# Will this change to a Trainium2 kernel pass its check?

The kernel runs 3 model parts in a row (nomic, lumina, bloom560) on the 8 cores of one Trainium2 chip. It is written with Tile and Bass and kept as a source tree under src/, which a build step joins into one file. The check builds it, runs it in the instruction-level simulator with the race detector on, and compares the outputs with a reference. The source before the change passes.

## The change

~~~diff
--- a/src/nomic/ffn.py
+++ b/src/nomic/ffn.py
@@ -33,31 +33,29 @@
         out.append((ps, core.pe.by(core.last_matmul)))
     return out
 def sibling(core, exchange, ready):
-    t = core.t
+    t, marks = core.t, []
     core.stream.need(core.nc.tensor, "n_wd")
     ready.wait(core.nc.tensor)
-    marks = []
     for j, (ps, done) in enumerate(_down(core, SIB, MAIN, 0, True)):
         marks.append(copy_out(core, j, t["n_part_main"][:, HALF * j:HALF * (j + 1)], ps, done))
         core.banks.slot[j].give(marks[-1])
-    main = exchange.post("n_rs_main", lambda r: [(r ^ 1, t["n_rs_main"][:, :], t["n_part_main"][:, :])], marks)
-    marks = []
-    core.n_rests = _down(core, RESTS, 2 * REST, 2, True)
+    return exchange.post("n_rs_main", lambda r: [(r ^ 1, t["n_rs_main"][:, :], t["n_part_main"][:, :])], marks)
+def rests(core):
+    t, marks = core.t, []
+    core.n_rests = _down(core, RESTS, 2 * REST, 0, True)
     for j, (ps, done) in enumerate(core.n_rests):
         marks.append(copy_out(core, j, t["n_part_rest"][REST:2 * REST, HALF * j:HALF * (j + 1)], ps[REST:2 * REST, :], done))
-    rest = exchange.post("n_rs_rest", lambda r: [(r ^ 1, t["n_rs_rest"][:, :], t["n_part_rest"][REST:2 * REST, :])], marks)
-    return main, rest
-def own(core, main_came, rest_came):
-    t, pe, c = core.t, core.nc.tensor, core.c
-    mains = _down(core, OWN, MAIN, 0, False)
-    out = []
-    for rows, halves, came, name in ((MAIN, mains, main_came, "main"), (REST, core.n_rests, rest_came, "rest")):
-        came.wait(pe)
-        for j, (ps, _) in enumerate(halves):
-            cols = slice(HALF * j, HALF * (j + 1))
-            ident = c["ident"][0:rows, 0:rows]
-            pairs = [(ident, t[f"n_x1_{name}"][0:rows, cols]), (ident, t[f"n_rs_{name}"][0:rows, cols])]
-            accumulate(core, ps[0:rows, :], pairs, start=False, skip_group_check=name == "rest")
-        out.append(([ps[0:rows, :] for ps, _ in halves], core.pe.by(core.last_matmul)))
-    return out
+    return marks
+def share_rests(core, exchange, marks):
+    t = core.t
+    return exchange.post("n_rs_rest", lambda r: [(r ^ 1, t["n_rs_rest"][:, :], t["n_part_rest"][REST:2 * REST, :])], marks)
+def own(core, name, came):
+    t, pe, rows = core.t, core.nc.tensor, MAIN if name == "main" else REST
+    halves = _down(core, OWN, MAIN, 2, False) if name == "main" else core.n_rests
+    came.wait(pe)
+    for j, (ps, _) in enumerate(halves):
+        cols, ident = slice(HALF * j, HALF * (j + 1)), core.c["ident"][0:rows, 0:rows]
+        pairs = [(ident, t[f"n_x1_{name}"][0:rows, cols]), (ident, t[f"n_rs_{name}"][0:rows, cols])]
+        accumulate(core, ps[0:rows, :], pairs, start=False, skip_group_check=name == "rest")
+    return [ps[0:rows, :] for ps, _ in halves], core.pe.by(core.last_matmul)
 
--- a/src/nomic/finish.py
+++ b/src/nomic/finish.py
@@ -11,7 +11,7 @@
         cols = slice(HALF * j, HALF * (j + 1))
         mark = core.dve.by(v.scalar_tensor_tensor(mid[0:rows, cols], halves[j], mo.mean(rows), t["n_rows"][0:rows, 2, cols],
                                                   core.alu.subtract, core.alu.mult))
-        core.banks.slot[2 * n + j].give(mark)
+        core.banks.slot[2 - 2 * n + j].give(mark)
     mark.wait(v)
     inv.wait(v)
     return core.dve.by(v.scalar_tensor_tensor(y[0:rows, :], mid[0:rows, :], mo.inv(rows), t["n_rows"][0:rows, 3, :],
--- a/src/nomic/flow.py
+++ b/src/nomic/flow.py
@@ -106,20 +106,23 @@
     fold = l_fold.Fold(core, mod_came)
     hid = n_ffn.hidden(core, marks, came, fold.between)
     b_cache.load_keys(core, [core.pe.mark()])
-    main_came, rest_came = n_ffn.sibling(core, exchange, hid)
+    main_came = n_ffn.sibling(core, exchange, hid)
     core.pin_table()
     x1.wait(pe)
-    main, rest = n_ffn.own(core, main_came, rest_came)
-    fed = core.pe.mark()
-    y_main = n_fin.normalize(core, 0, MAIN, "main", *main)
+    y_main = n_fin.normalize(core, 0, MAIN, "main", *n_ffn.own(core, "main", main_came))
     l_fold.gate_rows(core, 0)
     xn = l_hand.normalize(core, y_main)
+    rests = n_ffn.rests(core)
+    own = l_hand.turn(core, (core.banks.slot[4], core.banks.slot[6]), xn)
+    near, far = l_hand.share(core, exchange, own)
+    rest_came = n_ffn.share_rests(core, exchange, rests)
     l_fold.biases(core, False)
-    own = l_hand.turn(core, (core.banks.slot[4], core.banks.slot[0]), xn)
-    near, far = l_hand.share(core, exchange, own)
     l_fold.biases(core, True)
     l_fold.gate_rows(core, 1)
+    rest = n_ffn.own(core, "rest", rest_came)
+    fed = core.pe.mark()
     y_rest = n_fin.normalize(core, 1, REST, "rest", *rest)
+    rest_came.left.wait(v)
     lefts = [main_came.left, rest_came.left, *(m.left for m in arrived)]
     core.l_padded = l_att.surround(core, exchange, [*core.now(), *lefts])
     y_came = n_fin.gather(core, exchange, [y_main, y_rest, *far])
--- a/src/nomic/plan.py
+++ b/src/nomic/plan.py
@@ -50,10 +50,10 @@
     f.take("n_xhat_rest", [REST, D], BF16)
     h = Region(core, F2, P, (N_FFN, N_FFN))
     h.take("n_silu", [128, 2, UNIT], BF16)
-    m = Region(core, h.at, P, (N_FIN, N_FIN))
-    m.take("n_mid_main", [128, D], F32)
-    m.take("n_mid_rest", [REST, D], F32)
-    h.take("n_hidT", [128, FT, UNIT], BF16)
+    h.take("n_hidT", [128, FT, UNIT], BF16, (N_FFN, N_FIN))
     h.take("n_part_main", [128, D], BF16, (N_FFN, N_FIN))
     h.take("n_part_rest", [2 * REST, D], BF16, (N_FFN, N_FIN))
+    h.life = (N_FIN, N_FIN)
+    h.take("n_mid_main", [128, D], F32)
+    h.take("n_mid_rest", [REST, D], F32)
 
~~~

## Review

The change splits the rest rows off from the main rows in src/nomic/ffn.py, swaps bank slots in src/nomic/finish.py and moves tiles in src/nomic/plan.py. What do the unchanged lines of src/nomic/ffn.py show about the way _down takes bank slots?

~~~text
$ cat -n src/nomic/ffn.py | sed -n '1,65p'
1	from src.common.glu import copy_out, first_tiles, tile
2	from src.common.mm import accumulate
3	from src.common.sems import Ring, Slot
4	from src.nomic.config import BLOCK, D, FT, KD, MAIN, REST, UNIT
5	HALF = D // 2
6	FIRST = 4
7	OWN, SIB, RESTS = slice(0, MAIN), slice(MAIN, 2 * MAIN), slice(2 * MAIN, UNIT)
8	def _tile(core, m):
9	    t, dests = core.t, []
10	    for first, n, at in ((0, MAIN, 0), (MAIN, REST, 2 * MAIN)):
11	        cols = t["n_hidT"][:, m, at:at + 2 * n].rearrange("p (i j) -> p i j", j=n)
12	        dests.append((cols, lambda view, a=first, n=n: view.rearrange("p (i j) -> p i j", j=BLOCK)[:, :, a:a + n]))
13	    cols = slice(128 * m, 128 * (m + 1))
14	    return [*([t[name][:, k, cols] for k in range(KD)] for name in ("n_wg", "n_wu")), dests]
15	def hidden(core, ready, came, between):
16	    t, pe = core.t, core.nc.tensor
17	    core.stream.need(pe, "n_wg", "n_wu")
18	    core.glu_banks = core.banks.ring(4, 5, 6, 7)
19	    silu = Ring(Slot(t["n_silu"][:, i, :]) for i in range(2))
20	    parts = [(marks, [t["n_x1T"][:, s, k, :] for k in range(KD)], BLOCK, range(FIRST)) for s, marks in enumerate((ready, (came,)))]
21	    mark = first_tiles(core, core.banks.ring(4, 5, 6, 7, 0, 1, 2, 3), [_tile(core, m) for m in range(FIRST)], parts, silu)
22	    rhs = [t["n_x1T"][:, :, k, :] for k in range(KD)]
23	    for m in range(FIRST, FT):
24	        mark = tile(core, *_tile(core, m)[:2], rhs, UNIT, silu, _tile(core, m)[2])
25	        between(m)
26	    return mark
27	def _down(core, which, rows, first, close):
28	    t, pe, out = core.t, core.nc.tensor, []
29	    for j in range(2):
30	        cols = slice(HALF * j, HALF * (j + 1))
31	        ps = core.banks.slot[first + j].take(pe)[0:rows, 0:HALF]
32	        accumulate(core, ps, [(t["n_hidT"][:, k, which], t["n_wd"][:, k, cols]) for k in range(FT)], stop=close)
33	        out.append((ps, core.pe.by(core.last_matmul)))
34	    return out
35	def sibling(core, exchange, ready):
36	    t = core.t
37	    core.stream.need(core.nc.tensor, "n_wd")
38	    ready.wait(core.nc.tensor)
39	    marks = []
40	    for j, (ps, done) in enumerate(_down(core, SIB, MAIN, 0, True)):
41	        marks.append(copy_out(core, j, t["n_part_main"][:, HALF * j:HALF * (j + 1)], ps, done))
42	        core.banks.slot[j].give(marks[-1])
43	    main = exchange.post("n_rs_main", lambda r: [(r ^ 1, t["n_rs_main"][:, :], t["n_part_main"][:, :])], marks)
44	    marks = []
45	    core.n_rests = _down(core, RESTS, 2 * REST, 2, True)
46	    for j, (ps, done) in enumerate(core.n_rests):
47	        marks.append(copy_out(core, j, t["n_part_rest"][REST:2 * REST, HALF * j:HALF * (j + 1)], ps[REST:2 * REST, :], done))
48	    rest = exchange.post("n_rs_rest", lambda r: [(r ^ 1, t["n_rs_rest"][:, :], t["n_part_rest"][REST:2 * REST, :])], marks)
49	    return main, rest
50	def own(core, main_came, rest_came):
51	    t, pe, c = core.t, core.nc.tensor, core.c
52	    mains = _down(core, OWN, MAIN, 0, False)
53	    out = []
54	    for rows, halves, came, name in ((MAIN, mains, main_came, "main"), (REST, core.n_rests, rest_came, "rest")):
55	        came.wait(pe)
56	        for j, (ps, _) in enumerate(halves):
57	            cols = slice(HALF * j, HALF * (j + 1))
58	            ident = c["ident"][0:rows, 0:rows]
59	            pairs = [(ident, t[f"n_x1_{name}"][0:rows, cols]), (ident, t[f"n_rs_{name}"][0:rows, cols])]
60	            accumulate(core, ps[0:rows, :], pairs, start=False, skip_group_check=name == "rest")
61	        out.append(([ps[0:rows, :] for ps, _ in halves], core.pe.by(core.last_matmul)))
62	    return out
~~~

In src/nomic/ffn.py, _down takes slot[first + j] on PE at line 31; the new rests takes slots 0 and 1 and the new own main takes slots 2 and 3. What order of phases, and which orders between exchanges, does src/nomic/flow.py set around these functions?

~~~text
$ cat -n src/nomic/flow.py | sed -n '70,149p'
70	            att.lend(4, 6)
71	        if i > 3:
72	            single.wait(pe)
73	            core.padded.wait(pe)
74	            next(maxima)()
75	        n_qkv.value(core, vring, next(tiles))
76	    turned = rope.flush()
77	    for kt in tiles:
78	        n_qkv.value(core, vring, kt)
79	        next(maxima)()
80	    turned.wait(pe)
81	    came.left.wait(v)
82	    att.spread_pair("n_pair")
83	    att.take((0, 2), (4, 5, 6), 7)
84	    free = [*core.now(), came.left]
85	    n_in.up(core, free)
86	    l_in.modulation(core)
87	    small(core)
88	    att.open()
89	    core.act.mark().wait(pe)
90	    att.run()
91	    arrived = n_att.send(core, exchange, att.scaled)
92	    core.stream.quiet(arrived[-1])
93	    n_in.down(core, free)
94	    tiles = n_out.begin(core, arrived)
95	    core.params.turn(core.banks.slot[4])
96	    core.params.ready.wait(act)
97	    scond = l_mod.condition(core)
98	    core.pin_table()
99	    l_prep.turn(core, core.banks.ring(5, 6), core.dve.mark())
100	    tiles = n_out.project(core, tiles, arrived)
101	    l_mod.matvec(core, range(5), scond)
102	    marks = n_out.normalize(core, tiles)
103	    came = n_out.send(core, exchange, marks)
104	    mod_came = l_mod.share(core, exchange, l_mod.matvec(core, range(5, 9), scond))
105	    x1 = n_out.natural(core)
106	    fold = l_fold.Fold(core, mod_came)
107	    hid = n_ffn.hidden(core, marks, came, fold.between)
108	    b_cache.load_keys(core, [core.pe.mark()])
109	    main_came, rest_came = n_ffn.sibling(core, exchange, hid)
110	    core.pin_table()
111	    x1.wait(pe)
112	    main, rest = n_ffn.own(core, main_came, rest_came)
113	    fed = core.pe.mark()
114	    y_main = n_fin.normalize(core, 0, MAIN, "main", *main)
115	    l_fold.gate_rows(core, 0)
116	    xn = l_hand.normalize(core, y_main)
117	    l_fold.biases(core, False)
118	    own = l_hand.turn(core, (core.banks.slot[4], core.banks.slot[0]), xn)
119	    near, far = l_hand.share(core, exchange, own)
120	    l_fold.biases(core, True)
121	    l_fold.gate_rows(core, 1)
122	    y_rest = n_fin.normalize(core, 1, REST, "rest", *rest)
123	    lefts = [main_came.left, rest_came.left, *(m.left for m in arrived)]
124	    core.l_padded = l_att.surround(core, exchange, [*core.now(), *lefts])
125	    y_came = n_fin.gather(core, exchange, [y_main, y_rest, *far])
126	    core.l_units = l_ffn.Units(core)
127	    banks = core.banks.ring(0, 1, 2, 3)
128	    core.kt_ready = [b_cache.turn(core, banks, two) for two in range(8)][-2:]
129	    core.stream.hold(*far)
130	    core.l_units.load(7, [fed, *lefts])
131	    l_in.out_projection(core, core.kt_ready)
132	    core.l_units.load(2, [*core.kt_ready, *lefts])
133	    return own, near, far, y_came
~~~

In src/nomic/ffn.py, the old RESTS accumulators stayed in slots 2 and 3 from line 45 until the rest normalize in src/nomic/finish.py gave them back. Where does src/nomic/plan.py place n_hidT, the part tiles and the mid tiles, and which phases do their lives name?

~~~text
$ cat -n src/nomic/plan.py | sed -n '1,80p'
1	from src.common.arena import Region
2	from src.common.core import BF16, F32
3	from src.common.layout import A, F1, F2, P, P_FOLDED, P_MOD, W, WO
4	from src.common.norms import Moments
5	from src.common.stages import L_OUT, N_ATT, N_FFN, N_FIN, N_OUT, N_PREP, N_QKV
6	from src.nomic.config import BLOCK, D, FT, HEADS, KD, OWN, REST, T, UNIT
7	def place(core):
8	    w = Region(core, W, A, (N_PREP, N_FFN))
9	    w.take("n_wqkv", [128, 3, KD, 64 * HEADS], BF16, (N_PREP, N_QKV))
10	    w.take("n_wo", [128, KD, D], BF16, (N_PREP, N_OUT))
11	    w.take("n_wg", [128, KD, FT * 128], BF16)
12	    Region(core, P_FOLDED, P_MOD, (N_PREP, N_QKV)).take("n_wB", [128, KD, 128], BF16)
13	    s = Region(core, w.at, A, (N_QKV, N_ATT))
14	    s.take("n_KA", [128, T], BF16)
15	    s.take("n_QA", [128, OWN], BF16)
16	    core.t["n_att_at"] = s
17	    u = Region(core, WO, F2, (N_ATT, N_FFN))
18	    u.take("n_wu", [128, KD, FT * 128], BF16)
19	    u.take("n_wd", [128, FT, D], BF16)
20	    a = Region(core, A, F1, (N_PREP, N_FIN))
21	    a.take("n_rows", [128, 4, D], BF16)
22	    a.take("n_x_main", [128, D], BF16, (N_PREP, N_OUT))
23	    a.take("n_x_rest", [REST, D], BF16, (N_PREP, N_OUT))
24	    core.t["n_mo"] = [Moments(a, f"n_mo{i}", 2) for i in range(2)]
25	    a.take("n_mixT", [128, KD, BLOCK], BF16, (N_ATT, N_OUT))
26	    a.take("n_mixA", [128, OWN], BF16, (N_ATT, N_OUT))
27	    a.take("n_mixB", [64, OWN], BF16, (N_ATT, N_OUT))
28	    a.take("n_x1_main", [128, D], BF16, (N_OUT, N_FIN))
29	    a.take("n_x1_rest", [REST, D], BF16, (N_OUT, N_FIN))
30	    a.take("n_x1T", [128, 2, KD, BLOCK], BF16, (N_OUT, N_FFN))
31	    a.take("n_rs_main", [128, D], BF16, (N_FFN, N_FIN))
32	    a.take("n_rs_rest", [REST, D], BF16, (N_FFN, N_FIN))
33	    e = Region(core, F1, F2 + 1024, (N_PREP, N_QKV))
34	    e.take("n_xT", [128, 2, KD, OWN], BF16)
35	    e.take("n_tabT", [128, 2, T], BF16)
36	    core.t["n_rope_at"] = Region(core, e.at, e.at + 4608, (N_QKV, N_QKV))
37	    e.take("n_x_nat", [128, 10, D + 256], BF16, (N_PREP, N_PREP))
38	    e.at += 1024 + 2560
39	    e.take("n_cs", [128, 2, 10, 32], BF16, (N_PREP, N_PREP))
40	    k = Region(core, F2 + 1024, P, (N_PREP, N_ATT))
41	    k.take("n_KT", [128, HEADS, T], BF16)
42	    k.take("n_QT", [128, HEADS, OWN], BF16)
43	    k.take("n_V", [128, T // 128, HEADS, 128], BF16)
44	    core.t["n_sums_at"] = Region(core, k.at, P, (N_QKV, N_ATT))
45	    f = Region(core, F1, WO, (N_FIN, L_OUT))
46	    f.take("n_y_main", [128, D], BF16)
47	    f.take("n_y_rest", [REST, D], BF16)
48	    f.life = (N_OUT, N_OUT)
49	    f.take("n_xhat_main", [128, D], BF16)
50	    f.take("n_xhat_rest", [REST, D], BF16)
51	    h = Region(core, F2, P, (N_FFN, N_FFN))
52	    h.take("n_silu", [128, 2, UNIT], BF16)
53	    m = Region(core, h.at, P, (N_FIN, N_FIN))
54	    m.take("n_mid_main", [128, D], F32)
55	    m.take("n_mid_rest", [REST, D], F32)
56	    h.take("n_hidT", [128, FT, UNIT], BF16)
57	    h.take("n_part_main", [128, D], BF16, (N_FFN, N_FIN))
58	    h.take("n_part_rest", [2 * REST, D], BF16, (N_FFN, N_FIN))
~~~

src/nomic/plan.py ends n_wd at N_FFN (lines 17 to 19), yet rests would read it later; open hazards are n_wd bytes, moved mid tiles, slots 0 to 3, 4 and 6, exchange counts, and PE or DVE order. Which regions over the whole of src/ are placed, and which ones begin or end at F2, P, WO or F1?

~~~text
$ grep -rnE 'Region\(|_place\(|core\.place\(|alloc_sbuf' src
src/bloom/plan.py:7:    Region(core, KEYS, F1, (L_QKV, B_ATT)).take("b_KT", [128, B, PAST], BF16)
src/bloom/plan.py:8:    Region(core, P, P + 16384, (L_ATT, B_ATT)).take("b_V", [128, B, 2, 256], BF16)
src/bloom/plan.py:9:    Region(core, WO, WO + 18432, (N_FIN, N_FIN)).take("b_K", [128, B, 2, 256], BF16)
src/bloom/plan.py:10:    Region(core, P_WORK, P_WORK + 6144, (L_FFN, END)).take("b_wqkv", [128, 3, KD, 128], BF16)
src/bloom/plan.py:11:    a = Region(core, P_WORK + 9216, S, (L_FFN, END))
src/bloom/plan.py:16:    Region(core, F1, WO, (L_FFN, END)).take("b_wd", [128, FT, D], BF16)
src/bloom/plan.py:17:    c = Region(core, F2 + 6144 + 3072 + 6528, P, (L_FFN, END))
src/bloom/plan.py:48:    e = Region(core, F2 + 6144, F2 + 15744, (B_FFN, END))
src/schedule.py:32:    region = Region(core, LOW, W, (N_PREP, END))
src/common/arena.py:16:        self.tensors.append(self.nc.alloc_sbuf_tensor_at(name, shape, dtype, offset=offset))
src/common/arena.py:22:        t = self.core.place(name, shape, dtype, self.at, life or self.life)
src/common/consts.py:43:    staged = _load(core, Region(core, STAGING, STAGING + 2560, (N_PREP, N_PREP)), "const", narrow, core.stream)
src/nomic/plan.py:8:    w = Region(core, W, A, (N_PREP, N_FFN))
src/nomic/plan.py:12:    Region(core, P_FOLDED, P_MOD, (N_PREP, N_QKV)).take("n_wB", [128, KD, 128], BF16)
src/nomic/plan.py:13:    s = Region(core, w.at, A, (N_QKV, N_ATT))
src/nomic/plan.py:17:    u = Region(core, WO, F2, (N_ATT, N_FFN))
src/nomic/plan.py:20:    a = Region(core, A, F1, (N_PREP, N_FIN))
src/nomic/plan.py:33:    e = Region(core, F1, F2 + 1024, (N_PREP, N_QKV))
src/nomic/plan.py:36:    core.t["n_rope_at"] = Region(core, e.at, e.at + 4608, (N_QKV, N_QKV))
src/nomic/plan.py:40:    k = Region(core, F2 + 1024, P, (N_PREP, N_ATT))
src/nomic/plan.py:44:    core.t["n_sums_at"] = Region(core, k.at, P, (N_QKV, N_ATT))
src/nomic/plan.py:45:    f = Region(core, F1, WO, (N_FIN, L_OUT))
src/nomic/plan.py:51:    h = Region(core, F2, P, (N_FFN, N_FFN))
src/nomic/plan.py:53:    m = Region(core, h.at, P, (N_FIN, N_FIN))
src/lumina/plan.py:8:    w = Region(core, W, W + 9 * 6144, (L_QKV, L_FFN))
src/lumina/plan.py:11:    w = Region(core, FFN_STATE + 18432, F2, (L_FFN, L_FFN))
src/lumina/plan.py:14:    Region(core, WO, F2, (L_QKV, L_OUT)).take("l_wo", [128, KD, D], BF16)
src/lumina/plan.py:15:    Region(core, P, P_FOLDED, (N_PREP, N_FFN)).take("l_wraw", [128, 3, KD, 64 * HEADS], BF16)
src/lumina/plan.py:16:    Region(core, P_FOLDED, P_MOD, (N_FFN, L_QKV)).take("l_wf", [128, KX, 3 * 64 * HEADS], BF16)
src/lumina/plan.py:17:    Region(core, P_MOD, P_TABLES, (N_PREP, N_OUT)).take("l_wmod", [128, KD, MODS * 128], BF16)
src/lumina/plan.py:19:    e = Region(core, P_TABLES, S, (N_PREP, N_ATT))
src/lumina/plan.py:21:    Region(core, P_TABLES, S, (N_FFN, L_ATT)).take("l_m2", [128, D], BF16)
src/lumina/plan.py:25:    Region(core, P_WORK, S, (N_FFN, N_FFN)).take("l_fold", [128, 2, 3, 64 * HEADS], F32)
src/lumina/plan.py:26:    Region(core, P_WORK, S, (N_FIN, N_FIN)).take("l_xn", [128, D // 2], BF16)
src/lumina/plan.py:27:    Region(core, P_MOD, P_WORK, (N_FIN, L_QKV)).take("l_xnT", [128, 8, KX, BLOCK], BF16)
src/lumina/plan.py:28:    core.t["l_rope_at"] = Region(core, P_WORK, P_TABLES, (L_QKV, L_QKV))
src/lumina/plan.py:29:    core.t["l_att_at"] = Region(core, P_WORK, P_WORK + 12800, (L_ATT, L_ATT))
src/lumina/plan.py:30:    o = Region(core, P_WORK, P_WORK + 10400, (L_OUT, L_OUT))
src/lumina/plan.py:33:    Region(core, o.at, S, (L_FIN, L_FIN)).take("l_gated_y", [128, 512], F32)
src/lumina/plan.py:35:    e = Region(core, P + 16384, P_WORK, (L_OUT, L_FIN))
(47 lines in all)
~~~

The region search left sizes of tiles unknown, and src/nomic/plan.py line 56 shapes n_hidT by FT and UNIT. What are the values of MAIN, REST, BLOCK, UNIT, FT, D, KD and the stage names, and how does src/common/layout.py set F2, WO and P?

~~~text
$ grep -rnE '(MAIN|REST|BLOCK|UNIT|FT|KD|D|OWN|N_FIN|N_FFN|N_OUT|N_ATT|L_[A-Z]+).* = ' src
src/bloom/config.py:1:B, D, FF, E, PAST = 16, 1024, 4096, 64, 512
src/bloom/config.py:2:KD = D // 128
src/bloom/config.py:3:FT = FF // 8 // 128
src/bloom/config.py:8:SHARDS = {
src/common/stages.py:1:(N_PREP, N_QKV, N_ATT, N_OUT, N_FFN, N_FIN, L_QKV, L_ATT, L_OUT, L_FFN, L_FIN, B_ATT, B_FFN, END) = range(14)
src/common/layout.py:1:LOW, W, A, F1, WO, F2, P, S, END = 16512, 26624, 70400, 101248, 109568, 146432, 169728, 226304, 229368
src/common/layout.py:2:P_FOLDED = P + 13824
src/common/layout.py:3:P_MOD = P_FOLDED + 6912
src/nomic/config.py:1:T, D, FF, E = 1280, 768, 3072, 64
src/nomic/config.py:2:KD = D // 128
src/nomic/config.py:3:HEADS = 3
src/nomic/config.py:4:MAIN, REST = 128, 32
src/nomic/config.py:5:BLOCK = MAIN + REST
src/nomic/config.py:6:OWN = 4 * BLOCK
src/nomic/config.py:7:UNIT = 2 * BLOCK
src/nomic/config.py:8:FT = FF // 2 // 128
src/nomic/config.py:13:SHARDS = {
src/nomic/ffn.py:7:OWN, SIB, RESTS = slice(0, MAIN), slice(MAIN, 2 * MAIN), slice(2 * MAIN, UNIT)
src/build.py:155:LOADED = {}
src/build.py:162:        LOADED[name] = Module(name)
src/lumina/config.py:1:T, D, FF, E = 1024, 1536, 4096, 64
src/lumina/config.py:2:KD, KX = D // 128, D // 256
src/lumina/config.py:3:HEADS = 3
src/lumina/config.py:4:BLOCK, PAIR = 128, 256
src/lumina/config.py:6:UNIT = 512
src/lumina/config.py:7:FT = FF // 2 // 128
src/lumina/config.py:9:MODS = 9
src/lumina/config.py:12:SHARDS = {
~~~

src/common/layout.py and src/nomic/config.py give n_wu 18432 bytes from WO 109568 and n_wd 18432 bytes from 128000 to F2 146432; the region of b_K in N_FIN ends at 128000. Which lumina tiles lie in F2 to P, or in n_wd bytes, and in which stages?

~~~text
$ cat -n src/lumina/plan.py | sed -n '1,70p'
1	from src.common.arena import Region
2	from src.common.core import BF16, F32
3	from src.common.layout import END, F1, F2, FFN_STATE, KEYS, P, P_FOLDED, P_MOD, P_TABLES, P_WORK, S, W, WO
4	from src.common.norms import Moments
5	from src.common.stages import L_ATT, L_FFN, L_FIN, L_OUT, L_QKV, N_ATT, N_FFN, N_FIN, N_OUT, N_PREP, N_QKV
6	from src.lumina.config import BLOCK, D, EARLY, FT, HEADS, KD, KX, MODS, NEXT, PAIR, T
7	def place(core, low):
8	    w = Region(core, W, W + 9 * 6144, (L_QKV, L_FFN))
9	    for i in range(9):
10	        w.take(f"l_kept{i}" if i < 2 else f"l_unit{i - 2}", [128, 3072], BF16)
11	    w = Region(core, FFN_STATE + 18432, F2, (L_FFN, L_FFN))
12	    for i in range(7, 10):
13	        w.take(f"l_unit{i}", [128, 3072], BF16)
14	    Region(core, WO, F2, (L_QKV, L_OUT)).take("l_wo", [128, KD, D], BF16)
15	    Region(core, P, P_FOLDED, (N_PREP, N_FFN)).take("l_wraw", [128, 3, KD, 64 * HEADS], BF16)
16	    Region(core, P_FOLDED, P_MOD, (N_FFN, L_QKV)).take("l_wf", [128, KX, 3 * 64 * HEADS], BF16)
17	    Region(core, P_MOD, P_TABLES, (N_PREP, N_OUT)).take("l_wmod", [128, KD, MODS * 128], BF16)
18	    low.take("l_cs", [128, 2, T // 128, 32], BF16)
19	    e = Region(core, P_TABLES, S, (N_PREP, N_ATT))
20	    e.take("l_nat", [128, T // 128, 256], BF16)
21	    Region(core, P_TABLES, S, (N_FFN, L_ATT)).take("l_m2", [128, D], BF16)
22	    e.life = (N_QKV, L_QKV)
23	    e.take("l_tabT", [128, 2, T], BF16)
24	    low.take("l_m5", [128, D], BF16)
25	    Region(core, P_WORK, S, (N_FFN, N_FFN)).take("l_fold", [128, 2, 3, 64 * HEADS], F32)
26	    Region(core, P_WORK, S, (N_FIN, N_FIN)).take("l_xn", [128, D // 2], BF16)
27	    Region(core, P_MOD, P_WORK, (N_FIN, L_QKV)).take("l_xnT", [128, 8, KX, BLOCK], BF16)
28	    core.t["l_rope_at"] = Region(core, P_WORK, P_TABLES, (L_QKV, L_QKV))
29	    core.t["l_att_at"] = Region(core, P_WORK, P_WORK + 12800, (L_ATT, L_ATT))
30	    o = Region(core, P_WORK, P_WORK + 10400, (L_OUT, L_OUT))
31	    o.take("l_xn2", [128, D], BF16)
32	    o.at += 3072
33	    Region(core, o.at, S, (L_FIN, L_FIN)).take("l_gated_y", [128, 512], F32)
34	    o.take("l_h2T_own", [128, KD, BLOCK], BF16, (L_OUT, L_FFN))
35	    e = Region(core, P + 16384, P_WORK, (L_OUT, L_FIN))
36	    e.take("l_h2b", [128, KD, NEXT], BF16)
37	    e.take("l_x2b", [128, 8, NEXT], F32)
38	    e.take("l_bparts", [128, 1024], BF16)
39	    e.take("b_oparts", [128, 1024], BF16)
40	    e.take("l_x2b_own", [128, 8, NEXT], F32)
41	    e.take("l_h2b_own", [128, KD, NEXT], BF16)
42	    e.life = (L_FFN, L_FIN)
43	    e.take("l_hidb", [128, EARLY, NEXT], BF16)
44	    e.take("l_silu", [128, 2, PAIR + NEXT], BF16)
45	    core.t["spare"] = e
46	    s = Region(core, S, END, (N_PREP, L_FIN))
47	    s.take("l_scond", [128, KD], BF16)
48	    s.take("l_modc", [128, MODS], F32)
49	    s.take("l_modT", [128, 8, MODS], F32)
50	    s.take("l_plus", [128, 2, KD], F32)
51	    s.take("l_modb", [128, 8 * MODS], BF16)
52	    s.take("l_bias", [128, 2, 3], F32)
53	    s.take("l_vbias", [1, 64 * HEADS], BF16)
54	    s.take("l_ones", [1, 128], BF16)
55	    core.t["l_mo"] = [Moments(s, f"l_mo{i}", 4) for i in range(2)]
56	    core.t["small"] = s
57	    a = Region(core, F2, P, (L_QKV, L_ATT))
58	    a.take("l_KT", [128, HEADS, T], BF16)
59	    a.take("l_QT", [128, HEADS, T], BF16)
60	    a.take("l_V", [128, T // 128, HEADS, 128], BF16)
61	    a.life = (L_ATT, L_OUT)
62	    a.take("l_mixA", [128, T], BF16)
63	    a.take("l_mixB", [64, T], BF16)
64	    Region(core, F1 + 3072, WO, (L_QKV, L_OUT)).take("l_mixT", [128, KD, BLOCK], BF16)
65	    Region(core, F1 + 6144, WO, (L_QKV, L_ATT)).take("l_QA", [128, T], BF16)
66	    Region(core, W + 9 * 6144, KEYS, (L_QKV, L_ATT)).take("l_KA", [128, T], BF16)
67	    b = Region(core, F2, P, (L_OUT, L_FIN))
68	    b.take("l_x2", [128, D], F32)
69	    b.life = (L_OUT, L_FFN)
70	    b.take("l_h2T", [128, KD, BLOCK], BF16)
~~~

The change waits rest_came.left on DVE, and share_rests posts after l_hand.share. How are exchange.post, its semaphores and the mark named left defined over src/, and which file holds them?

~~~text
$ grep -rnE 'def post|class .*xchange|\.left\b|exchange\.|def now|fed\b|def pin_table' src
src/bloom/flow.py:20:    core.stream.hold(came.left)
src/bloom/out.py:16:    return exchange.post("b_oparts", parts_to_all(t["b_oparts"], B), [mark])
src/bloom/out.py:53:    return exchange.post("b_parts", to_first(lambda r: t["b_parts"][B * r:B * (r + 1), :], t["b_parts"][0:B, :]), [mark])
src/schedule.py:43:        exchange.emit()
src/common/core.py:26:    def now(self):
src/common/core.py:37:    def pin_table(self):
src/common/stream.py:22:        self.hold(*posts, *(p.left for p in posts))
src/common/exchange.py:16:        self.count, self.left, self.after, self.only = count, left, after, only
src/common/exchange.py:25:        self.mark.left = Mark(left, left.n)
src/common/exchange.py:51:            pool.remote_dma_fused(batch, local_sem=self.left.sem)
src/common/exchange.py:53:            pool.sem_inc(self.left.sem, max(self.own))
src/common/exchange.py:65:class Exchange:
src/common/exchange.py:68:    def post(self, name, moves, after=(), only=None, left=None):
src/common/exchange.py:79:        counts = {id(p.left): p.left for p in self.items if isinstance(p, Post)}
src/nomic/flow.py:81:    came.left.wait(v)
src/nomic/flow.py:84:    free = [*core.now(), came.left]
src/nomic/flow.py:113:    fed = core.pe.mark()
src/nomic/flow.py:123:    lefts = [main_came.left, rest_came.left, *(m.left for m in arrived)]
src/nomic/flow.py:130:    core.l_units.load(7, [fed, *lefts])
src/nomic/finish.py:25:    return exchange.post("n_y0", moves, marks)
src/nomic/attention.py:25:    return [exchange.post("n_mix_b", single, [scaled[1]]), exchange.post("n_mix_a0", pair(range(2)), [scaled[3]]),
src/nomic/attention.py:26:            exchange.post("n_mix_a1", pair(range(2, 4), slice(0, 64)), [scaled[4]]),
src/nomic/attention.py:27:            exchange.post("n_mix_a2", pair(range(2, 4), slice(64, 128)), [scaled[5]])]
src/nomic/ffn.py:43:    main = exchange.post("n_rs_main", lambda r: [(r ^ 1, t["n_rs_main"][:, :], t["n_part_main"][:, :])], marks)
src/nomic/ffn.py:48:    rest = exchange.post("n_rs_rest", lambda r: [(r ^ 1, t["n_rs_rest"][:, :], t["n_part_rest"][REST:2 * REST, :])], marks)
src/nomic/out_proj.py:69:    return exchange.post("n_x1T", lambda r: [(r ^ 1, t["n_x1T"][:, 1, :, :], t["n_x1T"][:, 0, :, :])], marks[-2:])
src/nomic/prep.py:31:    return exchange.post("n_xT", lambda r: [(r ^ 1, xT[:, 1, :, :], xT[:, 0, :, :])], marks)
src/lumina/handover.py:26:    near = exchange.post("l_xnT_pair", moves((1,)), ready), exchange.post("l_xnT_near", moves((2, 3)), ready)
src/lumina/handover.py:27:    far = exchange.post("l_xnT_far", moves((4, 5)), [near[1].left]), exchange.post("l_xnT_last", moves((6, 7)))
src/lumina/flow.py:75:    free = [*core.now(), y_came.left]
src/lumina/mod.py:20:    return exchange.post("l_mod", moves, [mark])
src/lumina/finish.py:25:    core.stored.setdefault(f"l_y1{store}", []).append(exchange.post(f"l_y1{q}", moves, [mark], FAR, "l_y1"))
src/lumina/attention.py:6:        after = [exchange.chore(lambda pool, view=view, value=value: pool.memset(view, value), after)]
src/lumina/attention.py:22:    return [exchange.post("l_mix_b", single, [scaled[1]]), exchange.post("l_mix_far", pair(range(4, 8)), [scaled[3]]),
src/lumina/attention.py:23:            exchange.post("l_mix_near0", pair(range(4), slice(0, 64)), [scaled[4]]),
src/lumina/attention.py:24:            exchange.post("l_mix_near1", pair(range(4), slice(64, 128)), [scaled[5]])]
src/lumina/ffn.py:74:    return exchange.post("l_bparts", parts_to_all(t["l_bparts"], NEXT), [mark])
src/lumina/ffn.py:96:    return q, cols, exchange.post(f"l_rs{q}", lambda r: [(r ^ 1, t["l_rs"][:, cols], t["l_part"][:, cols])], [mark], NEAR, "l_rs")
src/lumina/out_proj.py:32:        m.left.wait(core.nc.scalar)
src/lumina/out_proj.py:65:    came = exchange.post("l_h2T", lambda r: [(r ^ 1, t["l_h2T"][:, :, :], t["l_h2T_own"][:, :, :])], last)
(42 lines in all)
~~~

src/lumina/handover.py line 27 chains far after near's left. How do Post, left counts, the receive semaphores and the emit order in src/common/exchange.py work?

~~~text
$ cat -n src/common/exchange.py | sed -n '1,80p'
1	from concourse import bass
2	from src.common.sems import Mark
3	from src.common.topology import RANKS, address, die, engine_masks, rank_of
4	ROWS = 4
5	def _ones(masks):
6	    return sum(bin(m).count("1") for m in masks)
7	def _start(ap):
8	    return ap.start_partition() if str(ap.space).endswith("SB") or "SBUF" in str(ap.space) else 0
9	def _pieces(dst, src, engine, engines):
10	    at = (_start(dst) or _start(src)) // ROWS
11	    runs = sorted(range(engine, src.shape[0] // ROWS, engines), key=lambda j: ((at + j) >> 4, (at + j) & 7))
12	    first = len(runs) * engine // 16 % len(runs)
13	    return [([src[ROWS * j:ROWS * (j + 1)]], dst[ROWS * j:ROWS * (j + 1)]) for j in runs[first:] + runs[:first]]
14	class Post:
15	    def __init__(self, count, left, moves, after, only):
16	        self.count, self.left, self.after, self.only = count, left, after, only
17	        self.moves = [moves(r) for r in range(RANKS)]
18	        self._spread(16)
19	        if not self._even():
20	            self._spread(min(_ones([m]) for masks in self.masks for m in masks))
21	            assert self._even(), (self.came, self.own)
22	        count.n += max(self.came)
23	        left.n += max(self.own)
24	        self.mark = Mark(count, count.n)
25	        self.mark.left = Mark(left, left.n)
26	    def _spread(self, most):
27	        self.masks = [engine_masks(r, [(m[0], m[2].shape[0] // ROWS) for m in self.moves[r]], most, self.only) for r in range(RANKS)]
28	        self.own = [_ones(masks) for masks in self.masks]
29	        self.came = [0] * RANKS
30	        for moves, masks in zip(self.moves, self.masks):
31	            for (to, _, _), mask in zip(moves, masks):
32	                self.came[to] += _ones([mask])
33	    def _even(self):
34	        return len(set(self.came) - {0}) == 1 and len(set(self.own) - {0}) == 1
35	    def emit(self, pool, arm):
36	        r = rank_of(arm)
37	        for m in self.after:
38	            pool.wait_ge(m.count.sem, m.n)
39	        batch = []
40	        for (to, dst, src), mask in sorted(zip(self.moves[r], self.masks[r]), key=lambda m: die(m[0][0]) == die(r)):
41	            pa = address(arm, to)
42	            to_core = dict(rid=pa.rid, pnc=pa.pnc, write_sem=self.count.sem)
43	            if len(self.moves[r]) > 1:
44	                batch.append(bass.RemoteDMATransfer(dma_engine_mask=mask, srcs=[src], dsts=[bass.Dst(dst, **to_core)]))
45	                continue
46	            engines = [e for e in range(16) if mask >> e & 1]
47	            for i, e in enumerate(engines):
48	                pieces = [(s, [bass.Dst(d, **to_core)]) for s, d in _pieces(dst, src, i, len(engines))]
49	                batch.append(bass.RemoteDMATransfer(dma_engine_mask=1 << e, pieces=pieces))
50	        if batch:
51	            pool.remote_dma_fused(batch, local_sem=self.left.sem)
52	        else:
53	            pool.sem_inc(self.left.sem, max(self.own))
54	        if not self.came[r]:
55	            pool.sem_inc(self.count.sem, max(self.came))
56	class Chore:
57	    def __init__(self, count, build, after):
58	        self.count, self.build, self.after = count, build, after
59	        count.n += 1
60	        self.mark = Mark(count, count.n)
61	    def emit(self, pool, arm):
62	        for m in self.after:
63	            pool.wait_ge(m.count.sem, m.n)
64	        self.build(pool).then_inc(self.count.sem, 1)
65	class Exchange:
66	    def __init__(self, core):
67	        self.core, self.items = core, []
68	    def post(self, name, moves, after=(), only=None, left=None):
69	        p = Post(self.core.count(name), self.core.count((left or name) + "_left"), moves, list(after), only)
70	        self.items.append(p)
71	        p.mark.own = p.after
72	        return p.mark
73	    def chore(self, build, after=()):
74	        c = Chore(self.core.pool, build, list(after))
75	        self.items.append(c)
76	        return c.mark
77	    def emit(self):
78	        pool = self.core.nc.gpsimd
79	        counts = {id(p.left): p.left for p in self.items if isinstance(p, Post)}
80	        for arm in pool.switch_core_id(n=256):
~~~

The order in src/nomic/flow.py puts biases and gate_rows of l_fold between the start and the close of the rest accumulators in slots 0 and 1. Which lines of src/lumina/fold.py choose a bank for them?

~~~text
$ cat -n src/lumina/fold.py | sed -n '1,80p'
1	from src.common.heads import PAIR, SINGLE
2	from src.common.mm import accumulate
3	from src.common.sems import Ring, Slot
4	from src.lumina import mod
5	from src.lumina.config import KD, KX
6	PARTS = ((slice(0, 2), PAIR, 0), (slice(0, 2), SINGLE, 256), (slice(2, 3), slice(0, 192), 384))
7	class Fold:
8	    FIRST = 4
9	    def __init__(self, core, came):
10	        self.core, self.came = core, came
11	        self.ring = Ring(Slot(core.t["l_fold"][:, i, :, :]) for i in range(2))
12	    def between(self, m):
13	        core = self.core
14	        if m == self.FIRST:
15	            core.mod_ready = mod.vectors(core, self.came)
16	            for eng in (core.nc.scalar, core.nc.vector):
17	                core.stream.need(eng, "l_wraw")
18	        if 0 < m - self.FIRST <= KX:
19	            self._weights(m - self.FIRST - 1)
20	    def _weights(self, k):
21	        core, t, v = self.core, self.core.t, self.core.nc.vector
22	        raw, plus = t["l_wraw"], t["l_plus"]
23	        tmp = self.ring.next()
24	        tmp.take(core.nc.scalar)
25	        mark = core.on_act(tmp.view, raw[:, :, KX + k, :], "Copy", (core.mod_ready,), scale=plus[:, 0, KX + k:KX + k + 1])
26	        mark.wait(v)
27	        for n, heads, at in PARTS:
28	            low, high = raw[:, n, k, heads], tmp.view[:, n, heads]
29	            out = t["l_wf"][:, k, at:at + (heads.stop - heads.start) * (n.stop - n.start)].rearrange("p (n c) -> p n c", n=n.stop - n.start)
30	            mark = core.dve.by(v.scalar_tensor_tensor(out, low, plus[:, 0, k:k + 1], high, core.alu.mult, core.alu.add))
31	        tmp.give(mark)
32	def biases(core, single):
33	    t, pe = core.t, core.nc.tensor
34	    raw, mod0 = t["l_wraw"], t["l_modb"]
35	    if not single:
36	        core.stream.need(pe, "l_wraw")
37	        core.mod_ready.wait(pe)
38	        core.banks.slot[6].take(pe)
39	    ps = core.banks.slot[6].view
40	    for n in range(2):
41	        rows, col, heads = (slice(64 * n, 64 * (n + 1)), 2, SINGLE) if single else (slice(0, 128), n, PAIR)
42	        accumulate(core, ps[rows, col:col + 1], [(raw[:, n, k, heads], mod0[:, k:k + 1]) for k in range(KD)])
43	    if single:
44	        _kept(core, ps)
45	    else:
46	        accumulate(core, ps[0:1, 64:256], [(mod0[:, k:k + 1], raw[:, 2, k, :]) for k in range(KD)])
47	def _kept(core, ps):
48	    t, v = core.t, core.nc.vector
49	    core.pe.by(core.last_matmul).wait(v)
50	    gains = [core.params.col(f"l_gain{m}") for m in range(3)]
51	    mark = core.dve.by(v.tensor_copy(t["l_bias"][:, 0, :], ps[:, 0:3]))
52	    core.dve.by(v.tensor_copy(t["l_vbias"][:, :], ps[0:1, 64:256]))
53	    mark.wait(v)
54	    for m in range(3):
55	        last = core.dve.by(v.tensor_mul(t["l_bias"][:, 1, m:m + 1], t["l_bias"][:, 0, m:m + 1], gains[m]))
56	    core.banks.slot[6].give(last)
57	    last.wait(core.nc.scalar)
58	def gate_rows(core, n):
59	    t, pe = core.t, core.nc.tensor
60	    j, out = ((2, t["l_m2"]), (5, t["l_m5"]))[n]
61	    for q in range(3):
62	        bank = core.banks.slot[(5, 7)[q % 2]]
63	        ps = bank.take(pe)
64	        for i in range(4):
65	            col = KD * j + 4 * q + i
66	            lhsT = t["l_modb"][:, col:col + 1].to_broadcast([128, 128])
67	            inst = core.nc.tensor.matmul(ps[:, 128 * i:128 * (i + 1)], lhsT=lhsT, rhs=core.c["ident"], start=True, stop=True)
68	        bank.give(core.on_act(out[:, 512 * q:512 * (q + 1)], ps, "Copy", (core.pe.by(inst),)))
~~~

src/lumina/fold.py takes slots 5, 6 and 7 in biases and gate_rows, leaving 0 and 1 alone. src/lumina/plan.py puts l_KT, l_QT and l_V at F2 in L_QKV, over n_hidT, n_part_rest and the moved mids. What does src/lumina/flow.py run first on those bytes, and what does it wait for?

~~~text
$ cat -n src/lumina/flow.py | sed -n '1,62p'
1	from functools import partial
2	from src.bloom import attention as b_att
3	from src.bloom import cache as b_cache
4	from src.bloom import flow as bloom
5	from src.bloom import out as b_out
6	from src.common.rope import Rope
7	from src.lumina import attention as l_att
8	from src.lumina import ffn as l_ffn
9	from src.lumina import finish as l_fin
10	from src.lumina import out_proj as l_out
11	from src.lumina import qkv as l_qkv
12	from src.lumina.config import EARLY, FT, KD, UNIT
13	def layer(core, exchange, own, near, far, y_came):
14	    pe, v = core.nc.tensor, core.nc.vector
15	    rope = Rope(core, core.t["l_rope_at"], UNIT, "pairs", core.banks.ring(0, 4, 5), core.banks.ring(2), core.banks.ring(1))
16	    vring, tiles = core.banks.ring(3, 6, 7), iter(range(8))
17	    att = l_att.bound(core)
18	    maxima = iter(att.plan((1, 0), [partial(l_out.gate, core, k) for k in range(KD)]))
19	    jobs = [[l_qkv.job(core, kind, chunk) for kind in ("single", "keys", "queries")] for chunk in range(2)]
20	    def begin(chunk, first, *marks):
21	        for ms in (first, marks):
22	            for m in ms:
23	                m.wait(pe)
24	            l_qkv.value(core, vring, next(tiles))
25	        rope.flush()
26	        for job in jobs[chunk]:
27	            rope.open(job)
28	    begin(0, own, near[0])
29	    near[1].wait(pe)
30	    for job in jobs[0][:2]:
31	        rope.run(job)
32	        l_qkv.value(core, vring, next(tiles))
33	    rope.run(jobs[0][2])
34	    begin(1, [far[0]])
35	    far[1].wait(pe)
36	    for i, job in enumerate(jobs[1]):
37	        rope.run(job)
38	        if i == 1:
39	            single = core.dve.mark()
40	        if i == 2:
41	            att.lend(6, 4)
42	            vring = core.banks.ring(3)
43	            single.wait(pe)
44	            core.l_padded.wait(pe)
45	            next(maxima)()
46	        elif i == 0:
47	            l_qkv.value(core, vring, next(tiles))
48	    turned = rope.flush()
49	    next(maxima)()
50	    l_qkv.value(core, vring, next(tiles))
51	    for f in maxima:
52	        f()
53	        core.warm(core.banks.slot[1], 2)
54	    turned.wait(pe)
55	    for m in far:
56	        m.wait(v)
57	    att.spread_pair("l_pair")
58	    att.take((0, 2), (4, 5, 6), 7)
59	    b_cache.values(core, core.now())
60	    att.open()
61	    core.act.mark().wait(pe)
62	    att.run()
~~~

src/lumina/flow.py lines 28 to 33 write l_V and the rope outputs before PE waits for l_padded at line 44. What writes l_V, l_QT and l_KT in src/lumina/qkv.py?

~~~text
$ cat -n src/lumina/qkv.py | sed -n '1,50p'
1	from src.common.glu import copy_out
2	from src.common.mm import accumulate
3	from src.common.rope import Job, Norm
4	from src.lumina.config import BLOCK, EPS, HEADS, KX, UNIT
5	def _job(core, tile, chunk, dests):
6	    t = core.t
7	    span = slice(UNIT * chunk, UNIT * (chunk + 1))
8	    parts = []
9	    for half in range(2):
10	        slots = slice(4 * chunk + 2 * half, 4 * chunk + 2 * half + 2)
11	        pairs = [(t["l_wf"][:, k, 128 * tile:128 * (tile + 1)], t["l_xnT"][:, slots, k, :]) for k in range(KX)]
12	        parts.append((lambda view, at=UNIT // 2 * half: view[:, at:at + UNIT // 2].rearrange("p (a b) -> p a b", b=BLOCK), pairs))
13	    norm = Norm(t["l_bias"][:, 0, tile:tile + 1], core.params.col(f"l_gain{tile}"), t["l_bias"][:, 1, tile:tile + 1], EPS)
14	    tab = t["l_tabT"]
15	    return Job(parts, tab[:, 0, span], tab[:, 1, span], [(rows, d[:, span]) for rows, d in dests], norm)
16	def job(core, kind, chunk):
17	    t = core.t
18	    kinds = {"keys": (1, [(slice(0, 128), t["l_KA"])]), "queries": (0, [(slice(0, 128), t["l_QA"])]),
19	             "single": (2, [(slice(0, 64), t["l_QT"][0:64, 2, :]), (slice(64, 128), t["l_KT"][0:64, 2, :])])}
20	    tile, dests = kinds[kind]
21	    return _job(core, tile, chunk, dests)
22	def value(core, ring, b):
23	    t, pe = core.t, core.nc.tensor
24	    bank = ring.next()
25	    ps = bank.take(pe)[:, 0:64 * HEADS]
26	    accumulate(core, ps, [(t["l_xnT"][:, b, k, :], t["l_wf"][:, k, 384:576]) for k in range(KX)], stop=False)
27	    done = core.pe.by(accumulate(core, ps, [(t["l_ones"][:, :], t["l_vbias"][:, :])], start=False))
28	    bank.give(copy_out(core, b % 2 or b > 3, t["l_V"][:, b, :, 0:64], ps.rearrange("p (h e) -> p h e", e=64), done))
~~~

The lines of src/lumina/flow.py left the rope writes open. Which engine writes the final rope output in src/common/rope.py, and what does it wait for before it writes over n_part_rest bytes in l_QT?

~~~text
$ cat -n src/common/rope.py | sed -n '25,100p'
25	        while self.pending:
26	            self._turn(*self.pending.pop(0))
27	        return self.core.dve.mark()
28	    def open(self, job):
29	        bank = self.banks_in.next()
30	        ps = bank.take(self.core.nc.tensor)[:, 0:self.width]
31	        self.opened[id(job)] = bank, ps
32	        take, pairs = job.parts[0]
33	        accumulate(self.core, take(ps), pairs)
34	    def project(self, job):
35	        core, n = self.core, self.width
36	        if id(job) not in self.opened:
37	            self.open(job)
38	        bank, ps = self.opened.pop(id(job))
39	        for take, pairs in job.parts[1:]:
40	            accumulate(core, take(ps), pairs)
41	        done = core.pe.by(core.last_matmul)
42	        raw = self.raw.next()
43	        raw.take(core.nc.scalar)
44	        if job.norm:
45	            copied = core.on_act(raw.view[:, :], ps, "Identity", (done,), scale=job.norm.gain, bias=job.norm.gained)
46	            sq = self.square.next()
47	            sq.take(core.nc.scalar)
48	            squared = core.on_act(sq.view[:, :], ps, "Square", bias=job.norm.bias)
49	            bank.give(squared)
50	        else:
51	            sq = squared = None
52	            copied = core.on_act(raw.view[:, :], ps, "Copy", (done,))
53	            bank.give(copied)
54	        self.pending.append((job, raw, copied, sq, squared))
55	    def _scale(self, job, sq, squared):
56	        core, n = self.core, self.width
57	        bank = self.banks_norm.next()
58	        ps = bank.take(core.nc.tensor)[:, 0:n]
59	        squared.wait(core.nc.tensor)
60	        summed = core.pe.by(accumulate(core, ps, [(core.c["heads"], sq.view[:, :])]))
61	        sq.give(summed)
62	        slot = self.inv.next()
63	        ln, inv = slot.take(core.nc.scalar)
64	        mark = core.on_act(ln[:, :], ps, "Ln", (summed,), scale=1.0 / 64, bias=core.c[f"eps{job.norm.eps}"])
65	        bank.give(mark)
66	        return slot, inv, core.on_act(inv[:, :], ln[:, :], "Exp", (mark,), scale=-0.5)
67	    def _turn(self, job, raw, copied, sq, squared):
68	        core, n, v = self.core, self.width, self.core.nc.vector
69	        bank = self.banks_swap.next()
70	        ps = bank.take(core.nc.tensor)[:, 0:n]
71	        copied.wait(core.nc.tensor)
72	        swapped = core.pe.by(accumulate(core, ps, [(self.swap, raw.view[:, :])]))
73	        if job.norm:
74	            slot, inv, inverted = self._scale(job, sq, squared)
75	        part = self.part.next()
76	        part.take(v)
77	        copied.wait(v)
78	        core.dve.by(v.tensor_mul(part.view[:, 0, :], raw.view[:, :], job.cos))
79	        swapped.wait(v)
80	        both = core.dve.by(v.tensor_mul(part.view[:, 1, :], ps, job.sin))
81	        bank.give(both)
82	        raw.give(both)
83	        both.wait(v)
84	        one, two, last = part.view[:, 0, :], part.view[:, 1, :], v.tensor_add
85	        if job.norm:
86	            core.dve.by(v.tensor_add(one, one, two)).wait(v)
87	            inverted.wait(v)
88	            two, last = inv, v.tensor_mul
89	        for rows, dest in job.dests:
90	            mark = core.dve.by(last(dest, one[rows, :], two[rows, :]))
91	        if job.norm:
92	            slot.give(mark)
93	        part.give(mark)
~~~

rope writes l_QT on DVE, which now waits on rest_came.left. The simulator's own PSUM and DMA rules were not read and stay open. Does the changed kernel pass the check?

## Verdict

1. The change moves rests behind the main normalize, puts rest sums in slots 0 and 1 and main sums in 2 and 3, and moves the mids behind n_part_rest.
2. Memory: n_wd starts at 109568+18432=128000, where the region of b_K ends. l_wo waits for kt_ready, which follows rests; the first seven unit loads wait for fed. Hidden, part and mid tiles end at 146432+1280+7680+1536+1536+3072+3072=164608, below P.
3. Banks: sibling gives 0 and 1, finish gives 2, 3, then 0, 1. turn, biases and gate_rows use 4 to 7.
4. Queues: Pool sends n_rs_rest behind l_xnT_far, which waits for near's local left; no printed wait there depends on the rest arrival, so no cycle was found.
5. Heaviest risk: rope's DVE writes to l_QT could overtake the send of n_part_rest. Formerly the pair's own, with its PE wait for the rest arrival, stood before l_hand.turn; l_xnT is now posted before that wait. rest_came.left.wait(v) closes this. The main send stays ordered by the pair's l_xnT.
6. Pool memsets wait for now and lefts.
7. Simulator rules for PSUM groups and DMA were not read; open, but likely harmless.

Forecast: passes.

## The check

~~~text
tile_stack_nomic_lumina_bloom560.py: 50 modules, 2391 lines
Relative error of output 0 in the simulator: 4.432e-03
Relative error of output 1 in the simulator: 5.046e-03
Relative error of output 2 in the simulator: 6.592e-03
1 passed
~~~

## What the pass rests on

The changed kernel passed, with 5.046e-03 as the error of output 1; the pass does not show which order carries it. The wait on rest_came.left in src/nomic/flow.py is the order chosen for removal. Does the race detector find the rest send and the rope write unordered without that wait?

The DVE wait on rest_came.left guards n_part_rest at 156928 to 158464 until its send has left. The single job of rope writes l_QT[0:64, 2] from 156672 on, over partitions 32 to 63 that the send reads. The pair's l_xnT is now posted ahead of its n_rs_rest and of its PE wait for the rest arrival, so its arrival no longer proves receipt; l_padded is awaited on PE only in the third job of chunk 1. Without the wait, the send's read and DVE's write should be unordered: a data race, likely with correct values otherwise.

~~~diff
--- a/src/nomic/flow.py
+++ b/src/nomic/flow.py
@@ -122,7 +122,6 @@
     rest = n_ffn.own(core, "rest", rest_came)
     fed = core.pe.mark()
     y_rest = n_fin.normalize(core, 1, REST, "rest", *rest)
-    rest_came.left.wait(v)
     lefts = [main_came.left, rest_came.left, *(m.left for m in arrived)]
     core.l_padded = l_att.surround(core, exchange, [*core.now(), *lefts])
     y_came = n_fin.gather(core, exchange, [y_main, y_rest, *far])
~~~

A data race is likely: the detector should raise RaceCondition between the remote DMA read of n_part_rest and a DVE write of l_QT in the first single job of rope; the build should still succeed.

~~~text
tile_stack_nomic_lumina_bloom560.py: 50 modules, 2390 lines
E   concourse.bass_interp.WorkerRaceCondition: Worker process crashed during simulation: 1 (exit code 1), 2 (exit code 1), 3 (exit code 1), 4 (exit code 1), 5 (exit code 1), 6 (exit code 1), 7 (exit code 1), 8 (exit code 1)
E   Worker 1 raised bass_rust.RaceCondition: Single-core race (core 0)
E   WRITE(timed_kernel/l_QT_188) without proper synchronization with prior op READ(timed_kernel/n_part_rest_135) that updates n_rs_rest_left to 8, but this WRITE only waited on n_rs_rest_left >= 0. The prior op reads the source of core 0's remote-DMA group 12 and is complete once direction 0 of the group's 8 has arrived (directions are numbered from 0, transfer by transfer: first the read_sems of a transfer's sources on other cores, then the write_sems of its destinations; a group in which some transfer has neither has one more direction, which never arrives): it has arrived; core 1 semaphore 155: arrival value 1, this WRITE is ordered after 0 (semaphore values counted in increments since the start of the program). The prior op is SDMA packets on hostgen queue block 1 (after this core's REBASE #1) engines 0,1,2,3,8,9,10,11 (#8 on engine 0).
E   Prior Instruction I-5447 :  PL RemoteDMAHostgenTriggerAnt wait:S[act]>=148 out=[dt.bfloat16@timed_kernel/n_rs_rest_120_set:[[768, 4], [1, 768]], dt.bfloat16@timed_kernel/n_rs_rest_120_set+3072:[[768, 4], [1, 768]], dt.bfloat16@timed_kernel/n_rs_rest_120_set+6144:[[768, 4], [1, 768]], dt.bfloat16@timed_kernel/n_rs_rest_120_set+9216:[[768, 4], [1, 768]], dt.bfloat16@timed_kernel/n_rs_rest_120_set+12288:[[768, 4], [1, 768]], dt.bfloat16@timed_kernel/n_rs_rest_120_set+15360:[[768, 4], [1, 768]], dt.bfloat16@timed_kernel/n_rs_rest_120_set+18432:[[768, 4], [1, 768]], dt.bfloat16@timed_kernel/n_rs_rest_120_set+21504:[[768, 4], [1, 768]]] in=[dt.bfloat16@timed_kernel/n_part_rest_135_set+24576:[[768, 4], [1, 768]], dt.bfloat16@timed_kernel/n_part_rest_135_set+27648:[[768, 4], [1, 768]], dt.bfloat16@timed_kernel/n_part_rest_135_set+30720:[[768, 4], [1, 768]], dt.bfloat16@timed_kernel/n_part_rest_135_set+33792:[[768, 4], [1, 768]], dt.bfloat16@timed_kernel/n_part_rest_135_set+36864:[[768, 4], [1, 768]], dt.bfloat16@timed_kernel/n_part_rest_135_set+39936:[[768, 4], [1, 768]], dt.bfloat16@tim
E   Current Instruction I-2538 : DVE TensorTensor wait:S[act]>=165 out=[dt.bfloat16@timed_kernel/l_QT_188_set+2048:[[3072, 64], [1, 512]]] in=[dt.bfloat16@timed_kernel/rope_part0_2436_set:[[1024, 64], [1, 512]], dt.bfloat16@timed_kernel/rope_inv0_2441_set:[[512, 64], [1, 512]]] op=AluOpType.mult  update:S[dve]++1 layer=timed_kernel
E   Prior READ AP: PhysicalAccessPattern(ap=[[768, 4], [1, 768]], offset=24576, dtype=dt.bfloat16, dynamic_ap_info=None, memref='timed_kernel/n_part_rest_135', memsetref='timed_kernel/n_part_rest_135_set', shape_register=None, bass_ap=None)
E   Current WRITE AP: PhysicalAccessPattern(ap=[[3072, 64], [1, 512]], offset=2048, dtype=dt.bfloat16, dynamic_ap_info=None, memref='timed_kernel/l_QT_188', memsetref='timed_kernel/l_QT_188_set', shape_register=None, bass_ap=None)
E   Shadow view of prior READ:1496
E   Shadow view of current WRITE:1911
E   Prior Instruction Traceback:
E     File "test_sim_stack_nomic_lumina_bloom560.py", line 1161, in test_tile_stack_nomic_lumina_bloom560
E       _rtest()
E     File "test_sim_stack_nomic_lumina_bloom560.py", line 867, in test_tile_stack_nomic_lumina_bloom560
E       _ret = tile_stack_nomic_lumina_bloom560_kernel(tc, ins, outs)
E     File "src/main.py:8, in tile_stack_nomic_lumina_bloom560_kernel
E       schedule__run(tc, ins, outs)
E     File "src/schedule.py:43, in schedule__run
E       exchange.emit()
E     File "src/common/exchange.py:82, in emit
E       item.emit(pool, arm)
E     File "src/common/exchange.py:51, in emit
E       pool.remote_dma_fused(batch, local_sem=self.left.sem)
E     File "concourse/bass.py", line 778, in checked
E   Current Instruction Traceback:
E     File "test_sim_stack_nomic_lumina_bloom560.py", line 1161, in test_tile_stack_nomic_lumina_bloom560
E       _rtest()
E     File "test_sim_stack_nomic_lumina_bloom560.py", line 867, in test_tile_stack_nomic_lumina_bloom560
E       _ret = tile_stack_nomic_lumina_bloom560_kernel(tc, ins, outs)
E     File "src/main.py:8, in tile_stack_nomic_lumina_bloom560_kernel
E       schedule__run(tc, ins, outs)
E     File "src/schedule.py:42, in schedule__run
E       lumina_flow__layer(core, exchange, *nomic_flow__layer(core, exchange))
E     File "src/lumina/flow.py:31, in lumina_flow__layer
E       rope.run(job)
E     File "src/common/rope.py:23, in run
E       self._turn(*self.pending.pop(0))
E     File "src/common/rope.py:90, in _turn
E       mark = core.dve.by(last(dest, one[rows, :], two[rows, :]))
E   caused by RuntimeError: in instruction I-2538: OpDebugInfo(OpDebugInfoData { op_name: None, tensorizer_id: None, filename: Some("tile_stack_nomic_lumina_bloom560.py"), lineno: Some(658), bass_funcname: Some("common_rope__Rope._turn"), kernel_name: Some("test_tile_stack_nomic_lumina_bloom560:timed_kernel"), 
E   (The other workers' errors are in this exception's `raised`, and on stderr.)
1 failed
~~~

## Why

In src/nomic/flow.py the DVE wait on rest_came.left orders the send of n_part_rest before rope's DVE write to l_QT, whose bytes overlap it. With only that line removed, the run ended in RaceCondition: the write had waited only for n_rs_rest_left >= 0, while the send's read brings it to 8. With the line, the changed kernel passed. The source before the change passed without it; there PE's wait for the rest arrival stood before l_hand.turn, so the pair's l_xnT likely carried the order, which no run isolates. Nor do the runs isolate the moved mids, the swapped bank slots or the later reads of n_wd. In these runs, reuse of n_part_rest's bytes held with PE's wait for the rest arrival before l_hand.turn, or with DVE's wait on rest_came.left, and failed with neither.

Read before the verdict: src/nomic/ffn.py:1-65, src/nomic/flow.py:70-149, src/nomic/plan.py:1-80, src/lumina/plan.py:1-70, src/common/exchange.py:1-80, src/lumina/fold.py:1-80, src/lumina/flow.py:1-62, src/lumina/qkv.py:1-50, src/common/rope.py:25-100.
